# Will this change to a Trainium2 kernel pass its check?

The kernel runs 3 model parts in a row (aimv2, helium, llama1b) on the 8 cores of one Trainium2 chip. It is written with Tile and Bass and kept as a source tree under src/, which a build step joins into one file. The check builds it, runs it in the instruction-level simulator with the race detector on, and compares the outputs with a reference. The source before the change passes.

## The change

~~~diff
--- a/src/aimv2/plan.py
+++ b/src/aimv2/plan.py
@@ -63,7 +63,7 @@
         self.at = {}
         self.lay(ENTRY, arena.ENTRY, arena.ENTRY_KEYS)
         self.lay(TURNED, arena.ENTRY_KEYS, arena.ENTRY_END)
-        self.lay(SQUARE0, arena.RECEIVE + (TILES + 1) * KT * P * 2, arena.RECEIVE_END)
+        self.lay(SQUARE0, arena.RECEIVE + (TILES + 3) * KT * P * 2, arena.RECEIVE_END)
         self.lay(SQUARES, arena.ENTRY_KEYS, arena.ENTRY_END)
         self.lay(WEIGHTS, arena.WEIGHTS1, arena.WEIGHTS1_END)
         self.lay(SOFTMAX, arena.SOFTMAX1, arena.HEADS1)
--- a/src/common/arena.py
+++ b/src/common/arena.py
@@ -25,7 +25,7 @@
 HELIUM = SimpleNamespace(
     norm=(1, 0), raw=((6, 7), (6, 7), (4, 5)), swapped=(4, 5, 7), scores=((6, 7), (6, 7), (4, 5)), weights=(0, 1), project=(2, 5), halves=(7, 6),
 )
-LLAMA1B = SimpleNamespace(chain=3, qkv=2, past=2, values=2, keys=(6, 4, 5, 2))
+LLAMA1B = SimpleNamespace(chain=3, qkv=2, past=2, values=2, keys=(6, 4, 6, 2))
 class Arena:
     def __init__(self, nc, stack):
         self.nc = nc
--- a/src/helium/loads.py
+++ b/src/helium/loads.py
@@ -12,7 +12,10 @@
     return [(raw, raw[:], k.ins[name][:, :].rearrange("(p t) c -> p t c", p=P)) for raw, name in ((b.cosn, "helium_cos"), (b.sinn, "helium_sin"))]
 def load_front(k, b, after):
     low, high = rows(k, b, 0), rows(k, b, 1)
-    k.stream.load("load_helium", [*angles(k, b), low[0], high[0], *low[1:], *high[1:]], after=after)
+    k.stream.load("load_helium", [low[0], high[0], low[1]], after=after)
+def load_rest(k, b, after):
+    low, high = rows(k, b, 0), rows(k, b, 1)
+    k.stream.load("load_helium_r", [low[2], *high[1:], *angles(k, b)], after=after)
 def load_back(k, b, after):
     src = k.ins["helium_w_o"][:, :].rearrange("(k p) c -> p k c", p=P)
     k.stream.load("load_helium_o", pieces(b.wo, b.wo[:], src, 8), after=after)
--- a/src/llama1b/plan.py
+++ b/src/llama1b/plan.py
@@ -53,7 +53,7 @@
         self.lay(TURN_A, rows, rows + 1408)
         self.lay(TURN_B, rows + 2 * 1408, rows + 3 * 1408)
         self.lay(TURNED, rows + 4 * 1408, rows + 4 * 1408 + 704)
-        self.receive(ENTER, arena.RECEIVE + 12 * arena.K, arena.RECEIVE_END)
+        self.receive(ENTER, arena.RECEIVE + 10 * arena.K, arena.RECEIVE_END)
         enter = self.received
         self.lay(TAIL, self.receive(RECEIVE, receive_at, arena.RECEIVE_END), arena.SLAB)
         self.received += enter
--- a/src/schedule.py
+++ b/src/schedule.py
@@ -69,20 +69,18 @@
         (queries, a, 0, 1), (scores, a, 0), (exponents, a, 2),
         (warm, 4, 2), (divide, a, 1), (weights, a, 1), (exponents, a, 3), (warm, 5, 2), (copy, a, 1, dve), (mix, a, 1), (send_mix, a, 1),
         (divide, a, 2), (weights, a, 2), (warm, 6, 1), (copy, a, 2, act), (exponents, a, 0), (mix, a, 2), (send_mix, a, 2),
-        (divide, a, 3), (weights, a, 3), (warm, 5, 2), (copy, a, 3, dve), (mix, a, 3), (send_mix, a, 3),
+        (divide, a, 3), (weights, a, 3), (warm, 5, 2), (copy, a, 3, dve), (mix, a, 3),
         (divide, a, 0), gain(dve, a.wg, range(1)), (warm, 4, 1),
-        (project, a, 1), (send_x1, a, 1), (weights, a, 0), (copy, a, 0, act), gain(dve, a.wg, range(1, 5)), (gains.turn, 4, 2), (mix, a, 0),
-        (project, a, 2), (send_x1, a, 2), gain(dve, a.wg, range(5, 8)), gain(act, a.wu, range(2)),
-        (project, a, 3), (send_x1, a, 3), (send_mix, a, 0), (h_loads.load_front, b, [a.x1s[3]]), gain(act, a.wu, range(2, 4)), (warm, 7, 1),
+        (project, a, 1), (send_x1, a, 1), (send_mix, a, 3), (weights, a, 0), (copy, a, 0, act), gain(dve, a.wg, range(1, 5)), (gains.turn, 4, 2), (mix, a, 0),
+        (project, a, 2), (send_x1, a, 2), (h_loads.load_front, b, [a.x1s[2]]), gain(dve, a.wg, range(5, 8)), gain(act, a.wu, range(4)), (warm, 7, 2),
         (sq, a, 1, dve), gain(dve, a.wu, range(4, 8)),
-        (up, a, 1, 0, range(4)), (sums, a, 1), (roots, a, 1), (up, a, 1, 0, range(4, 8)), (halve, a, 1), (activate, a, 1), (up, a, 1, 1), (multiply, a, 1), (warm, 7, 1),
-        (turn, a, 1), (down, a, 1, dve, act), (send_down, a, 1),
-        (sq, a, 2, dve), (up, a, 2, 0), (h_weights.twice, b), (sums, a, 2), (roots, a, 2), scale(dve, 0, 0, range(4)), (halve, a, 2), (activate, a, 2),
-        (up, a, 2, 1), (sq, a, 3, act), scale(dve, 0, 0, range(4, 8)), (multiply, a, 2), (h_weights.angles, b, (4, 5)), (warm, 2, 3), (turn, a, 2),
-        scale(act, 1, 0, range(4)), scale(dve, 0, 1, range(8)), (warm, 2, 2),
-        (a_fold.run, a, 1), (a_fold.send, a, 1), (project, a, 0), scale(act, 1, 0, range(4, 8)), (down, a, 2, act, act),
-        (send_down, a, 2), (h_weights.add_up, b, 0), (up, a, 3, 0), (sums, a, 3), (roots, a, 3), scale(dve, 1, 1, range(8)),
-        (h_weights.add_up, b, 1), (halve, a, 3), (activate, a, 3), (up, a, 3, 1), (send_x1, a, 0), (multiply, a, 3), (warm, 7, 1),
+        (up, a, 1, 0, range(4)), (sums, a, 1), (roots, a, 1), (up, a, 1, 0, range(4, 8)), (halve, a, 1), (activate, a, 1), (up, a, 1, 1), (multiply, a, 1),
+        (project, a, 3), (turn, a, 1), scale(dve, 0, 0, range(4)), (down, a, 1, dve, act), (send_down, a, 1), (h_loads.load_rest, b, [a.dns[1]]),
+        (sq, a, 2, dve), (up, a, 2, 0), scale(act, 1, 0, range(5)), (sums, a, 2), (roots, a, 2), scale(dve, 0, 0, range(4, 8)), (halve, a, 2), (activate, a, 2),
+        (up, a, 2, 1), (multiply, a, 2), (turn, a, 2), scale(act, 1, 0, range(5, 8)), (h_weights.twice, b), (warm, 2, 3),
+        (a_fold.run, a, 1), (a_fold.send, a, 1), (send_x1, a, 3), (send_mix, a, 0), (h_loads.load_back, b, [a.ys[1]]),
+        (h_weights.add_up, b, 0), scale(dve, 0, 1, range(8)), (h_weights.angles, b, (4, 5)), (down, a, 2, act, act), (send_down, a, 2),
+        scale(dve, 1, 1, range(8)), (h_weights.add_up, b, 1), (warm, 7, 2),
     ]
 def helium(k, a, b, c):
     act, dve = k.act, k.dve
@@ -92,29 +90,28 @@
     swap, values, table, rotate = h_qkv.swap, h_qkv.values, h_norm.table, h_qkv.rotate
     mix = lambda t, h: [(h_att.mix, b, t, h), (h_att.send, b, t, h)]
     return [
-        (sq, a, b, 0, act), (h_loads.load_back, b, [a.zR[0]]), (l_loads.load_queries, c, [a.zR[0]]),
+        (sq, a, b, 0, act), (l_loads.load_queries, c, [a.ys[1]]),
         (products, a, b, 0, 0), (rounded, b, 0, 0), (sums, b, 0), (roots, b, 0), (products, a, b, 0, 1), (swap, b, 0, 0),
         (products, a, b, 0, 2), (rounded, b, 0, 1), (rotate, b, 0, 0), (swap, b, 0, 1), (values, b, 0), (spread, b, 0), (table, b, 0), (rotate, b, 0, 1),
-        (warm, 4, 3),
-        (scores, b, 0, 0), (scores, b, 0, 1), (exponents, b, 0, 0), (exponents, b, 0, 1), (warm, 5, 5),
-        (divide, b, 0, 0), (divide, b, 0, 1), (weights, b, 0, 0, dve), (weights, b, 0, 1, act), (warm, 5, 1), *mix(0, 0), *mix(0, 1), (fold, a, 2), (send_z, a, 2), (turn, a, 3),
-        (down, a, 3, dve, act), (a_up.squares, a, 0, act), (up, a, 0, 0), (a_up.sums, a, 0), (a_up.roots, a, 0), (a_up.halve, a, 0), (a_up.activate, a, 0),
-        (up, a, 0, 1), (send_down, a, 3), (a_up.multiply, a, 0), (a_fold.all_rows, a, 1, act, 3),
-        (h_project.run, a, b, 0), (l_loads.load_front, c, [b.mixb[0]]), (l_enter.send, b, c),
+        (a_project.run, a, 0), (a_up.squares, a, 3, act), (warm, 5, 1),
+        (scores, b, 0, 0), (scores, b, 0, 1), (exponents, b, 0, 0), (exponents, b, 0, 1), (up, a, 3, 0),
+        (divide, b, 0, 0), (divide, b, 0, 1), (weights, b, 0, 0, dve), (weights, b, 0, 1, act), (a_up.sums, a, 3), (a_up.roots, a, 3), *mix(0, 0), *mix(0, 1), (fold, a, 2), (send_z, a, 2),
+        (a_up.halve, a, 3), (a_up.activate, a, 3), (up, a, 3, 1), (a_project.send, a, 0), (a_up.multiply, a, 3), (turn, a, 3), (down, a, 3, dve, act), (send_down, a, 3),
+        (h_project.run, a, b, 0), (l_loads.load_front, c, [b.mixb[0]]), (l_enter.send, b, c), (a_fold.all_rows, a, 1, act, 3), (l_qkv.tables, c),
         (sq, a, b, 1, dve), (products, a, b, 1, 0), (rounded, b, 1, 0), (sums, b, 1), (roots, b, 1),
         (products, a, b, 1, 1), (swap, b, 1, 0), (products, a, b, 1, 2), (rounded, b, 1, 1), (rotate, b, 1, 0), (swap, b, 1, 1), (values, b, 1),
         (spread, b, 1), (table, b, 1), (rotate, b, 1, 1), (fold, a, 3), (send_z, a, 3),
-        (scores, b, 1, 0), (scores, b, 1, 1), (turn, a, 0), (l_qkv.tables, c),
+        (scores, b, 1, 0), (scores, b, 1, 1),
         (exponents, b, 1, 0), (exponents, b, 1, 1), (l_enter.turn, c), (l_enter.gain, c),
-        (l_loads.load_cache, c, "k", [0, 1], [c.xR]), (l_loads.load_cache, c, "v", [0, 1], [c.xR]), (l_loads.load_back, c, [c.xR]),
+        (l_loads.load_cache, c, "k", [0, 1], [c.xR, a.ys[3]]), (l_loads.load_cache, c, "v", [0, 1], [c.xR]), (l_loads.load_back, c, [c.xR]),
         (l_qkv.products, c, 0), (l_enter.sums, c), (l_enter.roots, c), (l_qkv.scale_tables, c), (divide, b, 1, 0), (divide, b, 1, 1),
-        (l_qkv.products, c, 1), (l_qkv.rotate, c), (weights, b, 1, 0, act), (weights, b, 1, 1, act), *mix(1, 0), *mix(1, 1), keys[0], keys[1],
+        (l_qkv.products, c, 1), (a_up.squares, a, 0, act), (l_qkv.rotate, c), (weights, b, 1, 0, act), (weights, b, 1, 1, act), (up, a, 0, 0), (a_up.sums, a, 0), *mix(1, 0), *mix(1, 1), (a_up.roots, a, 0), (a_up.halve, a, 0), (a_up.activate, a, 0), (up, a, 0, 1), (a_up.multiply, a, 0), keys[0], keys[1],
         (l_scores.spread, c), keys[2], keys[3], (sq, a, b, 2, dve), (products, a, b, 2, 0), (l_scores.scores, c), (rounded, b, 2, 0), (products, a, b, 2, 1), (sums, b, 2), (roots, b, 2), (l_scores.exponents, c),
         (swap, b, 2, 0), (products, a, b, 2, 2), (rounded, b, 2, 1), (rotate, b, 2, 0), (values, b, 2), (spread, b, 2), (swap, b, 2, 1), (table, b, 2), (l_scores.divide, c),
         (rotate, b, 2, 1),
         (h_project.send, b, 0), (outputs.store_y0, a, 1), (outputs.store_y1, b, 0), (l_mix.turn, c), (scores, b, 2, 0), (scores, b, 2, 1), (exponents, b, 2, 0), (exponents, b, 2, 1),
         (l_mix.values, c), (l_mix.lift, c), (l_mix.send, c), (divide, b, 2, 0), (weights, b, 2, 0, act), (divide, b, 2, 1), *mix(2, 0), (weights, b, 2, 1, dve), *mix(2, 1),
-        (down, a, 0, act, act), (send_down, a, 0), (a_fold.all_rows, a, 2, dve, 1),
+        (turn, a, 0), (down, a, 0, act, act), (send_down, a, 0), (a_fold.all_rows, a, 2, dve, 1),
         (h_project.run, a, b, 1), (h_project.send, b, 1), (outputs.store_y0, a, 2), (h_project.run_first, a, b, 2),
         (l_project.run, b, c), (outputs.send_y2, c), (h_project.run_second, b, 2), (h_project.run_half, b, 2, 0), (h_project.send_half, b, 0), (h_project.run_half, b, 2, 1), (h_project.send_half, b, 1),
         (fold, a, 0), (a_fold.rows, a, 0), (a_fold.send_rows, a, 0),
~~~

## Review

The change moves arena offsets in two plan.py files, one PSUM bank of LLAMA1B.keys, the helium loads, and the order of steps in src/schedule.py. Which steps stand in the order before the change, and how does the file put the lists of the kernels together?

~~~text
$ cat -n src/schedule.py | sed -n '1,80p'
1	from contextlib import ExitStack
2	from src import outputs
3	from src.aimv2 import attention as a_att
4	from src.aimv2 import fold as a_fold
5	from src.aimv2 import loads as a_loads
6	from src.aimv2 import mlp_down as a_down
7	from src.aimv2 import mlp_up as a_up
8	from src.aimv2 import norm as a_norm
9	from src.aimv2 import plan as a_plan
10	from src.aimv2 import project as a_project
11	from src.aimv2 import qkv as a_qkv
12	from src.common import arena, consts, exchange, gains
13	from src.common.core import Core
14	from src.common.play import CUT, play
15	from src.common.warm import warm
16	from src.helium import attention as h_att
17	from src.helium import loads as h_loads
18	from src.helium import norm as h_norm
19	from src.helium import plan as h_plan
20	from src.helium import project as h_project
21	from src.helium import qkv as h_qkv
22	from src.helium import weights as h_weights
23	from src.llama1b import cache as l_cache
24	from src.llama1b import enter as l_enter
25	from src.llama1b import loads as l_loads
26	from src.llama1b import mix as l_mix
27	from src.llama1b import plan as l_plan
28	from src.llama1b import project as l_project
29	from src.llama1b import qkv as l_qkv
30	from src.llama1b import scores as l_scores
31	def run(tc, ins, outs):
32	    with ExitStack() as stack:
33	        k = Core(tc, ins, outs, stack)
34	        a = a_plan.Plan(k.arena)
35	        b = h_plan.Plan(k.arena, a.receive_end)
36	        c = l_plan.Plan(k.arena, b.work_end, b.receive_end)
37	        k.gains = gains.Gains(k.arena, k.consts.end, arena.CONSTS_END)
38	        with exchange.opened(tc, a.received + b.received + c.received, 32) as k.exchange, tc.manual_schedule():
39	            play(k, "enter", enter(k, a, b, c))
40	            play(k, "aimv2", aimv2(k, a, b, c))
41	            play(k, "helium", helium(k, a, b, c))
42	def enter(k, a, b, c):
43	    dve = k.dve
44	    turn, copy, squares = a_norm.turn, a_norm.copy, a_norm.squares
45	    return [
46	        (a_loads.load_entry, a),
47	        (consts.first,), (warm, 7, 3), CUT,
48	        (consts.rest,), (h_weights.constants, b), CUT,
49	        (a_loads.load_mlp, a), (a_loads.load_own, a), (h_project.load_own, b),
50	        (warm, 7, 6), (turn, a, 0), (copy, a, 0, dve), (squares, a, 0), (warm, 7, 1), CUT,
51	        (gains.turn, 7, 1), (warm, 7, 1), CUT,
52	        (turn, a, 1), (copy, a, 1, dve), (squares, a, 1), (turn, a, 2), (copy, a, 2, dve), (squares, a, 2), (warm, 7, 1),
53	        (turn, a, 3), (copy, a, 3, dve), (squares, a, 3), (warm, 7, 4), (a_norm.roots, a),
54	    ]
55	def aimv2(k, a, b, c):
56	    act, dve = k.act, k.dve
57	    scores, exponents, copy, mix, send_mix = a_att.scores, a_att.exponents, a_att.copy, a_att.mix, a_att.send
58	    divide, weights = a_att.divide, a_att.weights
59	    project, send_x1 = a_project.run, a_project.send
60	    gain = lambda lane, w, tiles: (a_up.gains, a, lane, w, tiles)
61	    scale = lambda lane, half, part, tiles: (h_weights.scale, b, lane, half, part, tiles)
62	    sq, up, sums, roots = a_up.squares, a_up.products, a_up.sums, a_up.roots
63	    halve, activate, multiply, turn, down, send_down = a_up.halve, a_up.activate, a_up.multiply, a_up.turn, a_down.run, a_down.send
64	    queries, keys, values = a_qkv.copy_queries, a_qkv.copy_keys, a_qkv.copy_values
65	    return [
66	        (a_qkv.gains_qk, a), (a_qkv.gains_v, a), (a_norm.diagonals, a), (a_qkv.products_qk, a),
67	        (a_qkv.products_v, a, range(6)), (queries, a, 1, 1), (keys, a), (queries, a, 2, 2),
68	        (scores, a, 1), (a_qkv.products_v, a, (6, 7)), (scores, a, 2), (scores, a, 3), (exponents, a, 1), (values, a),
69	        (queries, a, 0, 1), (scores, a, 0), (exponents, a, 2),
70	        (warm, 4, 2), (divide, a, 1), (weights, a, 1), (exponents, a, 3), (warm, 5, 2), (copy, a, 1, dve), (mix, a, 1), (send_mix, a, 1),
71	        (divide, a, 2), (weights, a, 2), (warm, 6, 1), (copy, a, 2, act), (exponents, a, 0), (mix, a, 2), (send_mix, a, 2),
72	        (divide, a, 3), (weights, a, 3), (warm, 5, 2), (copy, a, 3, dve), (mix, a, 3), (send_mix, a, 3),
73	        (divide, a, 0), gain(dve, a.wg, range(1)), (warm, 4, 1),
74	        (project, a, 1), (send_x1, a, 1), (weights, a, 0), (copy, a, 0, act), gain(dve, a.wg, range(1, 5)), (gains.turn, 4, 2), (mix, a, 0),
75	        (project, a, 2), (send_x1, a, 2), gain(dve, a.wg, range(5, 8)), gain(act, a.wu, range(2)),
76	        (project, a, 3), (send_x1, a, 3), (send_mix, a, 0), (h_loads.load_front, b, [a.x1s[3]]), gain(act, a.wu, range(2, 4)), (warm, 7, 1),
77	        (sq, a, 1, dve), gain(dve, a.wu, range(4, 8)),
78	        (up, a, 1, 0, range(4)), (sums, a, 1), (roots, a, 1), (up, a, 1, 0, range(4, 8)), (halve, a, 1), (activate, a, 1), (up, a, 1, 1), (multiply, a, 1), (warm, 7, 1),
79	        (turn, a, 1), (down, a, 1, dve, act), (send_down, a, 1),
80	        (sq, a, 2, dve), (up, a, 2, 0), (h_weights.twice, b), (sums, a, 2), (roots, a, 2), scale(dve, 0, 0, range(4)), (halve, a, 2), (activate, a, 2),
~~~

Lines 31 to 80 showed the old order up to the second aimv2 tile and the one exchange that the three plans share. The receive_end of one plan feeds the next. Where in src/common/arena.py do RECEIVE, RECEIVE_END, ENTRY_KEYS and the LLAMA1B keys banks lie, and who shares those banks?

~~~text
$ cat -n src/common/arena.py | sed -n '1,80p'
1	from types import SimpleNamespace
2	from src.common.types import BF16, F32, P
3	SLAB = 207 * 1024
4	BANKS = 8
5	K = 1024
6	ENTRY, ENTRY_KEYS, ENTRY_END = 0, 16 * K, 24 * K
7	WEIGHTS1, WEIGHTS1_END = 24 * K, 49 * K
8	WORK1, WORK1_END = 49 * K, 88 * K
9	SOFTMAX1 = WORK1
10	HEADS1 = WORK1 + 8 * K
11	HIDDEN1, HIDDEN1_END = WORK1 + 12 * K, WORK1 + 12 * K + 7040
12	DOWN1 = WORK1_END - 11 * K
13	WEIGHTS2, WEIGHTS2_END = 88 * K, 112 * K
14	TWIN2, TWIN2_END = WEIGHTS2 + 8 * K, WEIGHTS2 + 16 * K
15	WORK2, WORK2_END = 112 * K, 132 * K
16	CONSTS, CONSTS_END = 132 * K, 136 * K
17	RECEIVE, RECEIVE_END = 136 * K, 206 * K
18	assert RECEIVE_END <= SLAB
19	AIMV2 = SimpleNamespace(
20	    rows=(0, 1, 2, 3), q=4, k=5, v=6, table=7,
21	    scores=(0, 1, 2, 3), weights=(4, 7), mix=(5, 6), project=(7, 1, 2, 3),
22	    gate=(4, 4, 6, 4), up=(5, 5, 7, 5), hidden=(0, 1), third=(4, 4, 6, 4), down=((6, 7), (2, 3), (2, 3), (2, 3)),
23	    fold=(2, 6, 2, 2), out=(2, 3, 3, 3),
24	)
25	HELIUM = SimpleNamespace(
26	    norm=(1, 0), raw=((6, 7), (6, 7), (4, 5)), swapped=(4, 5, 7), scores=((6, 7), (6, 7), (4, 5)), weights=(0, 1), project=(2, 5), halves=(7, 6),
27	)
28	LLAMA1B = SimpleNamespace(chain=3, qkv=2, past=2, values=2, keys=(6, 4, 5, 2))
29	class Arena:
30	    def __init__(self, nc, stack):
31	        self.nc = nc
32	        self.slab = stack.enter_context(nc.sbuf_tensor("slab", [P, SLAB // 2], BF16))
33	        self.base = nc.sbuf_base - SLAB
34	        self.bank = [stack.enter_context(nc.psum_tensor(f"bank{i}", [P, 512], F32)) for i in range(BANKS)]
35	        self.used = {}
36	    def place(self, name, shape, dtype, at, end=SLAB):
37	        size = 2 if dtype == BF16 else 4
38	        for n in shape[1:]:
39	            size *= n
40	        assert at % 64 == 0 and at + size <= end, (name, at, size, end)
41	        tensor = self.nc.alloc_sbuf_tensor_at(name, list(shape), dtype, offset=self.base + at)
42	        self.used[name] = (at, at + size)
43	        return tensor, -(-(at + size) // 64) * 64
44	    def lay(self, places, at, end, prefix=""):
45	        out = {}
46	        for name, (shape, dtype) in places.items():
47	            out[name], at = self.place(prefix + name, shape, dtype, at, end)
48	        return out, at
49	def wide(bank):
50	    return bank.bitcast(BF16)
~~~

The lines of src/schedule.py named a_plan.Plan as the first layout. Which names lie in which byte ranges in src/aimv2/plan.py, and how far does its receive area reach against the moved SQUARE0?

~~~text
$ cat -n src/aimv2/plan.py | sed -n '1,80p'
1	from src.aimv2.config import HIDDEN, KT, PARTS, STEP, TILES, TOKENS
2	from src.common import arena
3	from src.common.places import Places, per
4	from src.common.types import BF16, CORES, F32, P
5	ENTRY = {
6	    **per(TILES, "x", [P, KT * P], BF16),
7	    **per(2, "junk", [P, KT * P], BF16),
8	    "diag": ([P, 2, TILES, P], BF16),
9	    "table": ([P, TOKENS], F32),
10	}
11	TURNED = {"hT": ([P, KT, TOKENS], BF16)}
12	SQUARE = ([P, KT, P], BF16)
13	SQUARE0 = {"sq0": SQUARE}
14	SQUARES = {f"sq{t}": SQUARE for t in range(1, TILES)}
15	WEIGHTS = {
16	    **per(PARTS, "w1", [P, 2, STEP, P], BF16),
17	    "w1v": ([P, KT, P], BF16),
18	    "wo": ([P, KT, P], BF16),
19	    "wg": ([P, KT, HIDDEN], BF16),
20	    "wu": ([P, KT, HIDDEN], BF16),
21	    "wd": ([P, 3, KT * P], BF16),
22	}
23	SOFTMAX = {**per(TILES, "P", [P, TOKENS], BF16), **per(TILES, "PT", [P, TILES, P], BF16)}
24	HEADS = {
25	    "qT": ([P, TOKENS], BF16),
26	    "kT": ([P, TOKENS], BF16),
27	    "v": ([P, TILES, P], BF16),
28	}
29	ROWS = {
30	    **per(2, "tanh", [P, HIDDEN], F32),
31	    **per(2, "gate", [P, HIDDEN], F32),
32	    **per(2, "hid", [P, HIDDEN], BF16),
33	}
34	WORK = {
35	    "xs": ([P, TILES, P], BF16),
36	    **per(TILES, "mixs", [P, P], BF16),
37	    **per(TILES, "x1f", [P, P], F32),
38	    **per(TILES, "x1s", [P, P], BF16),
39	    **per(TILES, "ys", [P, P], BF16),
40	    **per(TILES, "yn", [P, P], BF16),
41	    "ssq": ([P, TILES], F32),
42	    "r": ([P, TILES], F32),
43	    "high": ([P, TILES], BF16),
44	    "low": ([P, TILES], F32),
45	    **per(TILES, "nmax", [P, 1], F32),
46	    **per(TILES, "rsum", [P, 1], F32),
47	    **per(TILES, "rinv", [P, 1], F32),
48	    **per(TILES, "mean", [P, 1], F32),
49	    **per(TILES, "rh", [P, 1], F32),
50	    **per(TILES, "c", [P, 1], F32),
51	}
52	DOWN = {**per(TILES, "dns", [P, KT, P], BF16), **per(TILES, "hidT", [P, 3, P], BF16)}
53	RECEIVE = {
54	    **per(TILES, "mixR", [P, CORES, P], BF16),
55	    **per(TILES, "x1R", [P, CORES, P], BF16),
56	    **per(TILES, "dnR", [P, CORES, P], BF16),
57	    **per(TILES - 1, "zR", [P, CORES, P], BF16),
58	    **per(TILES, "yN", [P, CORES, P], BF16),
59	}
60	class Plan(Places):
61	    def __init__(self, arena_):
62	        super().__init__(arena_, "a_")
63	        self.at = {}
64	        self.lay(ENTRY, arena.ENTRY, arena.ENTRY_KEYS)
65	        self.lay(TURNED, arena.ENTRY_KEYS, arena.ENTRY_END)
66	        self.lay(SQUARE0, arena.RECEIVE + (TILES + 1) * KT * P * 2, arena.RECEIVE_END)
67	        self.lay(SQUARES, arena.ENTRY_KEYS, arena.ENTRY_END)
68	        self.lay(WEIGHTS, arena.WEIGHTS1, arena.WEIGHTS1_END)
69	        self.lay(SOFTMAX, arena.SOFTMAX1, arena.HEADS1)
70	        self.lay(HEADS, arena.HEADS1, arena.HIDDEN1)
71	        self.lay(ROWS, arena.HIDDEN1, arena.HIDDEN1_END)
72	        self.lay(WORK, arena.HIDDEN1_END, arena.DOWN1)
73	        self.lay(DOWN, arena.DOWN1, arena.WORK1_END)
74	        self.receive_end = self.receive(RECEIVE, arena.RECEIVE, arena.RECEIVE_END)
~~~

The lines of src/schedule.py gave c its start from b.work_end and b.receive_end. Where does src/llama1b/plan.py put ENTER after the shift from 12 K to 10 K, and what else lies there?

~~~text
$ cat -n src/llama1b/plan.py | sed -n '1,80p'
1	from src.common import arena
2	from src.common.places import Places, per
3	from src.common.types import BF16, CORES, F32, P
4	from src.llama1b.config import GROUP, HEAD, HEADS, KT, OUT, PAIRS, PAST, QUARTERS, ROWS, SEQS, TILES
5	CACHE = {
6	    **per(2, "kc", [P, SEQS // 2, TILES, HEAD], BF16),
7	    "keysT": ([P, PAIRS, PAST], BF16),
8	    "vc": ([P, SEQS, TILES, HEAD], BF16),
9	}
10	FRONT_A = {"wq": ([P, KT, HEADS * HEAD], BF16)}
11	FRONT_B = {"wkv": ([P, 2, KT, HEAD], BF16)}
12	BACK = {"wo": ([P, KT, OUT], BF16)}
13	EARLY = {
14	    "cosn": ([P, 32], BF16),
15	    "sinn": ([P, 32], BF16),
16	    "ownT": ([SEQS, QUARTERS, P], BF16),
17	    "mixq": ([P, QUARTERS, HEAD], BF16),
18	    "trigr": ([P, 2, 2, 32], F32),
19	}
20	TURN_A = {"turnA": ([P, HEADS + 1, HEAD], F32), "vnew": ([SEQS, HEAD], BF16)}
21	TURN_B = {"turnB": ([P, HEADS + 1, HEAD], F32), "knew": ([P, SEQS], BF16)}
22	TURNED = {"turned": ([P, HEADS + 1, HEAD], BF16)}
23	SPREAD = {
24	    "spread": ([P, PAIRS * GROUP], BF16),
25	    "trig": ([P, 2, 2, 32], F32),
26	    "vparts": ([P, HEAD], BF16),
27	}
28	TAIL = {
29	    "sq": ([P, KT, SEQS], BF16),
30	    "xg": ([P, KT, GROUP], BF16),
31	    "weights": ([P, PAST + SEQS], BF16),
32	    "weightsT": ([P, TILES, ROWS], BF16),
33	    "mixs": ([P, 2, SEQS], BF16),
34	    "ys": ([SEQS, OUT], BF16),
35	    "mean": ([P, 1], F32),
36	    "r": ([P, 1], F32),
37	    "nmax": ([P, 3], F32),
38	    "rsum": ([P, 3], F32),
39	    "rinv": ([P, 1], F32),
40	}
41	ENTER = {"xR": ([SEQS, CORES, OUT], BF16)}
42	RECEIVE = {"mixR": ([P, CORES, 2, SEQS], BF16), "yN": ([SEQS, CORES, OUT], BF16)}
43	class Plan(Places):
44	    def __init__(self, arena_, work_at, receive_at):
45	        super().__init__(arena_, "l_")
46	        self.at = {}
47	        self.lay(CACHE, arena.ENTRY, arena.ENTRY_END)
48	        self.lay(FRONT_A, arena.TWIN2, arena.TWIN2_END)
49	        self.lay(SPREAD, self.lay(FRONT_B, arena.WEIGHTS1, arena.WEIGHTS1 + 4 * arena.K), arena.WEIGHTS1 + 6 * arena.K)
50	        self.lay(BACK, arena.RECEIVE, arena.RECEIVE + 8 * arena.K)
51	        self.lay(EARLY, work_at, arena.WORK2_END)
52	        rows = arena.HIDDEN1
53	        self.lay(TURN_A, rows, rows + 1408)
54	        self.lay(TURN_B, rows + 2 * 1408, rows + 3 * 1408)
55	        self.lay(TURNED, rows + 4 * 1408, rows + 4 * 1408 + 704)
56	        self.receive(ENTER, arena.RECEIVE + 12 * arena.K, arena.RECEIVE_END)
57	        enter = self.received
58	        self.lay(TAIL, self.receive(RECEIVE, receive_at, arena.RECEIVE_END), arena.SLAB)
59	        self.received += enter
~~~

ENTER moves from RECEIVE + 12 K to RECEIVE + 10 K, SQUARE0 from tile slot 5 to slot 7 after RECEIVE, and the aimv2 receive list is mixR, x1R, dnR, zR, yN. The change calls k.stream.load with a new name, load_helium_r, and new after lists. What does src/common/core.py do with the stream and with a busy bank?

~~~text
$ cat -n src/common/core.py | sed -n '1,80p'
1	from src.common.arena import Arena
2	from src.common.consts import Consts
3	from src.common.lanes import Lanes
4	from src.common.stream import Stream
5	class Core(Lanes):
6	    def __init__(self, tc, ins, outs, stack):
7	        super().__init__(tc)
8	        self.nc, self.ins, self.outs = tc.nc, ins, outs
9	        self.arena = Arena(tc.nc, stack)
10	        self.bank = self.arena.bank
11	        self.consts = Consts(self.arena, self.touched)
12	        self.stream = Stream(tc)
13	        self.exchange = None
14	        self.held, self.busy = {}, set()
15	    def take(self, lane, *names):
16	        self.wait_for(lane, *names)
17	        for name in names:
18	            if isinstance(name, int):
19	                assert name not in self.busy, f"bank {name} is still in use"
20	                self.busy.add(name)
21	    def wait_for(self, lane, *names):
22	        assert not self.busy & set(names), f"of banks {names} one is still in use"
23	        lane.wait(*(self.held.get(name) for name in names))
24	    def give(self, mark, *names):
25	        for name in names:
26	            self.held[name] = mark
27	            self.busy.discard(name)
28	        return mark
~~~

The plans gave shapes partly by names. Which values do KT, TILES, OUT, SEQS and the like have in the config files of src/?

~~~text
$ grep -rnE '^(KT|TILES|OUT|SEQS|HEADS|HEAD|PAIRS|PAST|GROUP|ROWS|QUARTERS|OUT_KT|PAIR|HIDDEN|PARTS|STEP|TOKENS|CORES|P)\b.*=' src
src/aimv2/config.py:1:TOKENS, WIDTH, HEAD, HIDDEN = 512, 1024, 128, 352
src/aimv2/config.py:2:TILES = TOKENS // 128
src/aimv2/config.py:4:KT = WIDTH // 128
src/aimv2/config.py:5:PARTS, STEP = 2, 4
src/aimv2/plan.py:24:HEADS = {
src/aimv2/plan.py:29:ROWS = {
src/common/types.py:8:P = 128
src/common/types.py:9:CORES = 8
src/llama1b/config.py:1:SEQS, WIDTH, HEAD, HEADS, PAST = 16, 2048, 64, 4, 512
src/llama1b/config.py:2:KT = 16
src/llama1b/config.py:3:TILES = PAST // 128
src/llama1b/config.py:4:PAIRS = SEQS // 2
src/llama1b/config.py:5:QUARTERS = 4
src/llama1b/config.py:7:ROWS = SEQS * HEADS
src/llama1b/config.py:9:OUT = 256
src/helium/config.py:1:TOKENS, HEAD, HEADS = 384, 128, 2
src/helium/config.py:2:TILES = TOKENS // 128
src/helium/config.py:3:KT = 8
src/helium/config.py:4:PAIR = 2
src/helium/config.py:5:OUT = 256
src/helium/config.py:6:OUT_KT = 16
~~~

core.py asserts that a bank is not taken while busy. How does src/common/stream.py order loads and which queue do they share?

~~~text
$ cat -n src/common/stream.py | sed -n '1,80p'
1	RING = 12
2	class Stream:
3	    def __init__(self, tc):
4	        self.tc, self.nc = tc, tc.nc
5	        self.ring = [tc.alloc_semaphore(f"load{i}") for i in range(RING)]
6	        self.next = 0
7	    def load(self, name, loads, queue="sync", after=(), cap=None):
8	        done, count, engine = {}, {}, getattr(self.nc, queue)
9	        with self.tc.tile_critical(name=name, done=done):
10	            if after:
11	                engine.keepalive_nop([engine.lower_ap(t[:]) for t in after])
12	                done[self.ring[self.next % RING], 16] = [t[:] for t in after]
13	            for tensor, dst, src in loads:
14	                i = self.next % RING
15	                self.next += 1
16	                count[i] = count.get(i, 0) + 16
17	                engine.dma_start(dst, src, **({"max_dma_last_dim": cap} if cap else {})).then_inc(self.ring[i], 16)
18	                done.setdefault((self.ring[i], count[i]), []).append(tensor[:])
19	def pieces(tensor, dst, src, step):
20	    n = dst.shape[1]
21	    return [(tensor, dst[:, i : min(i + step, n)], src[:, i : min(i + step, n)]) for i in range(0, n, step)]
~~~

What is the rest of the old order in src/schedule.py, with the tail of the helium list?

~~~text
$ cat -n src/schedule.py | sed -n '80,125p'
80	        (sq, a, 2, dve), (up, a, 2, 0), (h_weights.twice, b), (sums, a, 2), (roots, a, 2), scale(dve, 0, 0, range(4)), (halve, a, 2), (activate, a, 2),
81	        (up, a, 2, 1), (sq, a, 3, act), scale(dve, 0, 0, range(4, 8)), (multiply, a, 2), (h_weights.angles, b, (4, 5)), (warm, 2, 3), (turn, a, 2),
82	        scale(act, 1, 0, range(4)), scale(dve, 0, 1, range(8)), (warm, 2, 2),
83	        (a_fold.run, a, 1), (a_fold.send, a, 1), (project, a, 0), scale(act, 1, 0, range(4, 8)), (down, a, 2, act, act),
84	        (send_down, a, 2), (h_weights.add_up, b, 0), (up, a, 3, 0), (sums, a, 3), (roots, a, 3), scale(dve, 1, 1, range(8)),
85	        (h_weights.add_up, b, 1), (halve, a, 3), (activate, a, 3), (up, a, 3, 1), (send_x1, a, 0), (multiply, a, 3), (warm, 7, 1),
86	    ]
87	def helium(k, a, b, c):
88	    act, dve = k.act, k.dve
89	    scores, exponents, divide, weights, keys = h_att.scores, h_att.exponents, h_att.divide, h_att.weights, l_cache.steps(k, c)
90	    up, turn, down, send_down, fold, send_z = a_up.products, a_up.turn, a_down.run, a_down.send, a_fold.run, a_fold.send
91	    sq, products, sums, roots, rounded, spread = h_norm.squares, h_qkv.products, h_norm.sums, h_norm.roots, h_qkv.rounded, h_norm.spread
92	    swap, values, table, rotate = h_qkv.swap, h_qkv.values, h_norm.table, h_qkv.rotate
93	    mix = lambda t, h: [(h_att.mix, b, t, h), (h_att.send, b, t, h)]
94	    return [
95	        (sq, a, b, 0, act), (h_loads.load_back, b, [a.zR[0]]), (l_loads.load_queries, c, [a.zR[0]]),
96	        (products, a, b, 0, 0), (rounded, b, 0, 0), (sums, b, 0), (roots, b, 0), (products, a, b, 0, 1), (swap, b, 0, 0),
97	        (products, a, b, 0, 2), (rounded, b, 0, 1), (rotate, b, 0, 0), (swap, b, 0, 1), (values, b, 0), (spread, b, 0), (table, b, 0), (rotate, b, 0, 1),
98	        (warm, 4, 3),
99	        (scores, b, 0, 0), (scores, b, 0, 1), (exponents, b, 0, 0), (exponents, b, 0, 1), (warm, 5, 5),
100	        (divide, b, 0, 0), (divide, b, 0, 1), (weights, b, 0, 0, dve), (weights, b, 0, 1, act), (warm, 5, 1), *mix(0, 0), *mix(0, 1), (fold, a, 2), (send_z, a, 2), (turn, a, 3),
101	        (down, a, 3, dve, act), (a_up.squares, a, 0, act), (up, a, 0, 0), (a_up.sums, a, 0), (a_up.roots, a, 0), (a_up.halve, a, 0), (a_up.activate, a, 0),
102	        (up, a, 0, 1), (send_down, a, 3), (a_up.multiply, a, 0), (a_fold.all_rows, a, 1, act, 3),
103	        (h_project.run, a, b, 0), (l_loads.load_front, c, [b.mixb[0]]), (l_enter.send, b, c),
104	        (sq, a, b, 1, dve), (products, a, b, 1, 0), (rounded, b, 1, 0), (sums, b, 1), (roots, b, 1),
105	        (products, a, b, 1, 1), (swap, b, 1, 0), (products, a, b, 1, 2), (rounded, b, 1, 1), (rotate, b, 1, 0), (swap, b, 1, 1), (values, b, 1),
106	        (spread, b, 1), (table, b, 1), (rotate, b, 1, 1), (fold, a, 3), (send_z, a, 3),
107	        (scores, b, 1, 0), (scores, b, 1, 1), (turn, a, 0), (l_qkv.tables, c),
108	        (exponents, b, 1, 0), (exponents, b, 1, 1), (l_enter.turn, c), (l_enter.gain, c),
109	        (l_loads.load_cache, c, "k", [0, 1], [c.xR]), (l_loads.load_cache, c, "v", [0, 1], [c.xR]), (l_loads.load_back, c, [c.xR]),
110	        (l_qkv.products, c, 0), (l_enter.sums, c), (l_enter.roots, c), (l_qkv.scale_tables, c), (divide, b, 1, 0), (divide, b, 1, 1),
111	        (l_qkv.products, c, 1), (l_qkv.rotate, c), (weights, b, 1, 0, act), (weights, b, 1, 1, act), *mix(1, 0), *mix(1, 1), keys[0], keys[1],
112	        (l_scores.spread, c), keys[2], keys[3], (sq, a, b, 2, dve), (products, a, b, 2, 0), (l_scores.scores, c), (rounded, b, 2, 0), (products, a, b, 2, 1), (sums, b, 2), (roots, b, 2), (l_scores.exponents, c),
113	        (swap, b, 2, 0), (products, a, b, 2, 2), (rounded, b, 2, 1), (rotate, b, 2, 0), (values, b, 2), (spread, b, 2), (swap, b, 2, 1), (table, b, 2), (l_scores.divide, c),
114	        (rotate, b, 2, 1),
115	        (h_project.send, b, 0), (outputs.store_y0, a, 1), (outputs.store_y1, b, 0), (l_mix.turn, c), (scores, b, 2, 0), (scores, b, 2, 1), (exponents, b, 2, 0), (exponents, b, 2, 1),
116	        (l_mix.values, c), (l_mix.lift, c), (l_mix.send, c), (divide, b, 2, 0), (weights, b, 2, 0, act), (divide, b, 2, 1), *mix(2, 0), (weights, b, 2, 1, dve), *mix(2, 1),
117	        (down, a, 0, act, act), (send_down, a, 0), (a_fold.all_rows, a, 2, dve, 1),
118	        (h_project.run, a, b, 1), (h_project.send, b, 1), (outputs.store_y0, a, 2), (h_project.run_first, a, b, 2),
119	        (l_project.run, b, c), (outputs.send_y2, c), (h_project.run_second, b, 2), (h_project.run_half, b, 2, 0), (h_project.send_half, b, 0), (h_project.run_half, b, 2, 1), (h_project.send_half, b, 1),
120	        (fold, a, 0), (a_fold.rows, a, 0), (a_fold.send_rows, a, 0),
121	        (a_fold.all_rows, a, 3, dve, 0), (outputs.close,), (outputs.store_last, a, b, c),
122	    ]
~~~

The change takes up, squares and multiply of tiles 3 and 0 to new places. Which banks, tiles and waits does src/aimv2/mlp_up.py use per tile?

~~~text
$ cat -n src/aimv2/mlp_up.py | sed -n '1,80p'
1	from src.aimv2.config import EPS, GAIN_M, HID, HIDDEN, KT, STAT, turn_of
2	from src.common import norms
3	from src.common.arena import AIMV2, wide
4	from src.common.types import ACT, ALU, P
5	GATE, UP, TURN = AIMV2.gate, AIMV2.up, AIMV2.hidden
6	def gains(k, p, lane, w, tiles):
7	    for i in tiles:
8	        g = k.consts.gains1[:, GAIN_M + i : GAIN_M + i + 1]
9	        if lane is k.act:
10	            n = lane.add(k.nc.scalar.activation(w[:, i, :], w[:, i, :], ACT.Copy, scale=g))
11	        else:
12	            n = lane.add(lane.engine.tensor_scalar(w[:, i, :], w[:, i, :], g, None, ALU.mult))
13	        p.at["gained", id(w), i] = n
14	    lane.over(w)
15	def squares(k, p, t, lane):
16	    p.at["squared", t] = norms.square(k, lane, p.sq[t][:], p.x1R[t][:])
17	    lane.over(p.x1R[t], p.sq[t])
18	def products(k, p, t, part, tiles=range(KT)):
19	    nc, (number, w) = k.nc, ((GATE[t], p.wg), (UP[t], p.wu))[part]
20	    bank = k.bank[number]
21	    if tiles[0] == 0:
22	        k.take(k.pe, number)
23	    for j in tiles:
24	        k.pe.wait(p.at.get(("gained", id(w), j)))
25	        inst = nc.tensor.matmul(bank[:, 0:HIDDEN], p.x1R[t][:, j, :], w[:, j, :], start=j == 0, stop=j == KT - 1)
26	    p.at["multiplied", t, part] = k.pe.add(inst)
27	    k.pe.over(p.x1R[t], w, bank)
28	def sums(k, p, t):
29	    p.at["summed", t] = norms.sums(k, TURN[turn_of(t) % 2], p.sq[t], STAT, p.at["squared", t])
30	def roots(k, p, t):
31	    p.at["rooted", t] = norms.root(k, TURN[turn_of(t) % 2], p.mean[t], p.rh[t], 4 * EPS, p.at["summed", t])
32	def halve(k, p, t):
33	    k.dve.wait(p.at["rooted", t])
34	    p.at["halved", t] = k.dve.add(k.nc.vector.scalar_tensor_tensor(p.c[t][:], p.rh[t][:], 2.0, p.rh[t][:], ALU.mult, ALU.mult))
35	    k.dve.over(p.rh[t], p.c[t])
36	def activate(k, p, t):
37	    nc, i = k.nc, turn_of(t) % 2
38	    gate = k.bank[GATE[t]]
39	    k.take(k.act, ("tanh", i))
40	    k.act.wait(p.at["multiplied", t, 0], p.at["rooted", t])
41	    n = k.act.add(nc.scalar.activation(p.tanh[i][:], gate[:, 0:HIDDEN], ACT.Tanh, scale=p.rh[t][:]))
42	    k.act.over(p.rh[t])
43	    k.take(k.dve, ("gate", i))
44	    k.dve.wait(n)
45	    n = k.dve.add(nc.vector.scalar_tensor_tensor(p.gate[i][:], p.tanh[i][:], 1.0, gate[:, 0:HIDDEN], ALU.add, ALU.mult))
46	    p.at["gated", t] = k.give(n, GATE[t], ("tanh", i))
47	    k.dve.over(gate, p.tanh[i], p.gate[i])
48	def multiply(k, p, t):
49	    nc, i = k.nc, turn_of(t) % 2
50	    up = k.bank[UP[t]]
51	    k.take(k.dve, ("hid", i))
52	    k.dve.wait(p.at["multiplied", t, 1], p.at["gated", t], p.at["halved", t])
53	    for j, (first, w) in enumerate(HID):
54	        cols = slice(first, first + w)
55	        n = k.dve.add(nc.vector.scalar_tensor_tensor(p.hid[i][:, cols], up[:, cols], p.c[t][:], p.gate[i][:, cols], ALU.mult, ALU.mult))
56	        p.at["hidden", t, j] = n
57	    k.give(n, UP[t], ("gate", i))
58	    k.dve.over(up, p.gate[i], p.c[t], p.hid[i])
59	def turn(k, p, t):
60	    nc, i = k.nc, turn_of(t) % 2
61	    for j, (first, w) in enumerate(HID):
62	        number = (TURN[i], TURN[1 - i], AIMV2.third[t])[j]
63	        out = wide(k.bank[number])[0:w, 0:P]
64	        k.take(k.pe, number)
65	        k.pe.wait(p.at["hidden", t, j])
66	        n = k.pe.add(nc.tensor.transpose(out, p.hid[i][:, first : first + w], k.consts.ident[:]))
67	        k.act.wait(n)
68	        p.at["turned", t, j] = k.give(k.act.add(nc.scalar.copy(p.hidT[t][0:w, j, :], out)), number)
69	        k.act.over(k.bank[number], p.hidT[t])
70	    k.give(n, ("hid", i))
71	    k.pe.over(p.hid[i])
~~~

mlp_up.py gives bank GATE at activate and UP at multiply. What do scale, twice, add_up and angles in src/helium/weights.py read and wait for, now that their order moved?

~~~text
$ cat -n src/helium/weights.py | sed -n '1,80p'
1	from src.common.types import ACT, ALU, P
2	from src.helium.config import GAIN, HEADS, KT, PAIR, TILES
3	Q = HEADS * P
4	def queries(b, j, h):
5	    m, u = divmod(j, PAIR)
6	    return b.wq[:, m, u * Q + h * P : u * Q + (h + 1) * P]
7	def key_or_value(b, j, which):
8	    m, u = divmod(j, PAIR)
9	    at = (which * PAIR + u) * P
10	    return b.wkv[:, m, at : at + P]
11	def scale(k, b, lane, half, part, tiles):
12	    tensor = ((b.wq, b.wkv), (b.tq, b.tkv))[half][part]
13	    k.take(lane, "gains2")
14	    for i in tiles:
15	        m, u = divmod(i, PAIR)
16	        gain = GAIN + 2 * i + half
17	        g = k.consts.gains2[:, gain : gain + 1]
18	        w = tensor[:, m, :].rearrange("p (s u c) -> p s u c", s=2, u=PAIR)[:, :, u, :] if part else tensor[:, m, u * Q : (u + 1) * Q]
19	        if lane is k.act:
20	            n = lane.add(k.nc.scalar.activation(w, w, ACT.Copy, scale=g))
21	        else:
22	            n = lane.add(k.nc.vector.tensor_scalar(w, w, g, None, ALU.mult))
23	        b.at["scaled", half, part, i] = n
24	    lane.over(tensor)
25	def add_up(k, b, part):
26	    low, high = ((b.wq, b.tq), (b.wkv, b.tkv))[part]
27	    for m in range(KT // PAIR):
28	        k.dve.wait(*(b.at.get(("scaled", half, part, PAIR * m + u)) for half in range(2) for u in range(PAIR)))
29	        n = k.dve.add(k.nc.vector.tensor_tensor(low[:, m, :], low[:, m, :], high[:, m, :], ALU.add))
30	        for u in range(PAIR):
31	            b.at["added", part, PAIR * m + u] = n
32	    k.dve.over(low, high)
33	def twice(k, b):
34	    for i, raw in enumerate((b.cosn, b.sinn)):
35	        for s in range(2):
36	            n = k.pool.add(k.nc.gpsimd.tensor_copy(b.twice[:, i, :, :, s], raw[:]))
37	    b.at["twice"] = n
38	    k.pool.over(b.cosn, b.sinn, b.twice)
39	def angles(k, b, numbers):
40	    nc = k.nc
41	    k.pe.wait(b.at["twice"])
42	    for i, number in enumerate(numbers):
43	        bank = k.bank[number]
44	        k.take(k.pe, number)
45	        for t in range(TILES):
46	            source = b.twice[:, i, t, :, :].rearrange("p i s -> p (i s)")
47	            inst = nc.tensor.matmul(bank[:, t : TILES * P : TILES], source, k.consts.ident[:], start=t == 0, stop=t == TILES - 1)
48	        n = k.pe.add(inst)
49	        k.pe.over(b.twice)
50	        k.act.wait(n)
51	        n = k.act.add(nc.scalar.copy(b.angles[:, i, :], bank[:, 0 : TILES * P]))
52	        k.give(n, number, "angles")
53	        k.act.over(bank, b.angles)
54	def constants(k, b):
55	    k.pool.add(k.nc.gpsimd.memset(b.onesf[:], 1.0))
56	    k.pool.over(b.onesf)
~~~

stream.py reuses 12 ring semaphores, with counts starting anew at each load. Which pieces does src/helium/loads.py put in rows and in each load, and do the two new loads together cover the old list?

~~~text
$ cat -n src/helium/loads.py | sed -n '1,40p'
1	from src.common.stream import pieces
2	from src.common.types import P
3	from src.helium.config import HEADS, PAIR
4	def rows(k, b, half):
5	    (wq, wkv), first = ((b.wq, b.wkv), 0) if half == 0 else ((b.tq, b.tkv), 1024)
6	    loads = []
7	    for w, at, n, name in ((wq, 0, HEADS * P, "q"), (wkv, 0, P, "k"), (wkv, PAIR * P, P, "v")):
8	        src = k.ins[f"helium_w_{name}"][first : first + 1024, :].rearrange("(p m u) c -> p m (u c)", p=P, u=PAIR)
9	        loads.append((w, w[:, :, at : at + PAIR * n], src))
10	    return loads
11	def angles(k, b):
12	    return [(raw, raw[:], k.ins[name][:, :].rearrange("(p t) c -> p t c", p=P)) for raw, name in ((b.cosn, "helium_cos"), (b.sinn, "helium_sin"))]
13	def load_front(k, b, after):
14	    low, high = rows(k, b, 0), rows(k, b, 1)
15	    k.stream.load("load_helium", [*angles(k, b), low[0], high[0], *low[1:], *high[1:]], after=after)
16	def load_back(k, b, after):
17	    src = k.ins["helium_w_o"][:, :].rearrange("(k p) c -> p k c", p=P)
18	    k.stream.load("load_helium_o", pieces(b.wo, b.wo[:], src, 8), after=after)
~~~

helium rows lists queries, keys, values in index 0 to 2, so the two new loads cover low[0..2] and high[0..2]. LLAMA1B.keys changes bank 5 to bank 6 at its third entry. How do the keys steps in src/llama1b/cache.py use the four banks of LLAMA1B.keys, now 6, 4, 6, 2, and what do they wait for?

~~~text
$ cat -n src/llama1b/cache.py | sed -n '1,60p'
1	from src.common.arena import LLAMA1B, wide
2	from src.common.types import P
3	from src.llama1b.config import HEAD, PAIRS, SEQS, TILES
4	BANKS = LLAMA1B.keys
5	def turn(k, c, first, number, lane, copy):
6	    nc, bank, half = k.nc, k.bank[number], c.kc[first // (PAIRS // 2)]
7	    k.take(k.pe, number)
8	    out = wide(bank)[:].rearrange("p (j t c) -> p j t c", j=2, t=TILES)
9	    for j in range(2):
10	        for t in range(TILES):
11	            for s in range(2):
12	                keys = half[:, (2 * (first + j) + s) % (SEQS // 2), t, :]
13	                inst = nc.tensor.transpose(out[s * HEAD : (s + 1) * HEAD, j, t, :], keys, k.consts.ident[:])
14	    n = k.pe.add(inst)
15	    k.pe.over(half)
16	    lane.wait(n)
17	    dst = c.keysT[:, first : first + 2, :].rearrange("p j (t c) -> p j t c", t=TILES)
18	    c.at["keys", first] = k.give(lane.add(copy(dst, out)), number)
19	    lane.over(bank, c.keysT)
20	def steps(k, c):
21	    act, dve = (k.act, k.nc.scalar.copy), (k.dve, k.nc.vector.tensor_copy)
22	    return [(turn, c, 2 * i, BANKS[i], *(act, act, dve, dve)[i]) for i in range(4)]
~~~

The bank holds in cache.py give each key bank at its copy. The lines do not show how a ring semaphore is freed. That point stays open and is weighed as unlikely to fail. The place, bank and order hazards come out closed or likely closed.

## Verdict

1. The change moves project, squares and up of aimv2 tiles 3 and 0 later, splits the helium load, moves SQUARE0, ENTER and one key bank.
2. Places: x1R starts at RECEIVE + 8 K, 2 K per tile. ENTER (SEQS rows, 4 K) now covers 10 K to 14 K, x1R[1] and x1R[2]; sq0 covers 14 K to 16 K, x1R[3]. xR and sq0 do not overlap. Tiles 1 and 2 are multiplied in the aimv2 list, before the mixb[0] send that the peers need for l_enter.send. sq0 is written after up of tile 3, sections later.
3. Rows: tile 0 uses index 1 of tanh, gate and hid; turnA, turnB and turned lie on index 0, whose last aimv2 user, turn of tile 3, now comes before l_qkv.
4. Banks: gate 4 is busy until activate. The helium mixes between use 6 and 7, weights 0 and 1, the fold 2. Key bank 6 is given at each copy (cache.py line 18).
5. Loads: front and rest cover the old eight; wq and tq are in front, before their first scale.
6. Heaviest: ring semaphores used again by the two loads, and Tile's tracking of overlapping tensors. Neither was read in lib/, so both stay open; likely harmless.

Forecast: passes.

## The check

~~~text
tile_stack_aimv2_helium_llama1b.py: 45 modules, 1743 lines
Relative error of output 0 in the simulator: 3.684e-03
Relative error of output 1 in the simulator: 6.046e-03
Relative error of output 2 in the simulator: 7.658e-03
1 passed
~~~

## What the pass rests on

The check passed with all three errors below 1e-2, so the new places and orders hold. ENTER now avoids x1R[3], which up of tile 3 reads after the mixb[0] send. Which lines of lib/concourse/tile.py name shared_outs, a peer or a barrier?

~~~text
$ grep -rnE 'shared_outs|overlap|peer|barrier|remote write|handshake' lib/concourse/tile.py
(library or docs, not printed)
~~~

The place of ENTER is then the guard to remove. Does the race detector report a peer's write of l_xR over a_x1R3 once ENTER is back at 12 K?

ENTER at RECEIVE + 10 K keeps l_xR, which the peers write, off a_x1R3 at 14 K to 16 K. A peer's l_enter.send needs this core's mixb[0] send, yet up of tile 3, part 1, reads x1R3 after that send, so nothing seems to order the two. With ENTER at 12 K, l_xR covers x1R2 and x1R3, and the kernel should fail with a data race between the remote write and the PE read.

~~~diff
--- a/src/llama1b/plan.py
+++ b/src/llama1b/plan.py
@@ -53,7 +53,7 @@
         self.lay(TURN_A, rows, rows + 1408)
         self.lay(TURN_B, rows + 2 * 1408, rows + 3 * 1408)
         self.lay(TURNED, rows + 4 * 1408, rows + 4 * 1408 + 704)
-        self.receive(ENTER, arena.RECEIVE + 10 * arena.K, arena.RECEIVE_END)
+        self.receive(ENTER, arena.RECEIVE + 12 * arena.K, arena.RECEIVE_END)
         enter = self.received
         self.lay(TAIL, self.receive(RECEIVE, receive_at, arena.RECEIVE_END), arena.SLAB)
         self.received += enter
~~~

The build should pass. The race detector should then stop the run with a RaceCondition between a peer's broadcast into l_xR and the matmuls that read a_x1R3 in up of tile 3.

~~~text
tile_stack_aimv2_helium_llama1b.py: 45 modules, 1743 lines
E   concourse.bass_interp.WorkerRaceCondition: Worker process crashed during simulation: 1 (exit code 1), 2 (exit code 1), 3 (exit code 1), 4 (exit code 1), 5 (exit code 1), 6 (exit code 1), 7 (exit code 1), 8 (exit code 1)
E   Worker 1 raised bass_rust.RaceCondition: Multi-core race on timed_kernel/l_xR_326: prior op issued by core 0, current op issued by core 7 (detected on core 0)
E   WRITE(timed_kernel/l_xR_326) without proper synchronization with prior op READ(timed_kernel/a_x1R3_210) which is core 0 PE instruction #414, but this WRITE is only synchronized with core 0 PE instructions through #398.
E   Prior Instruction I-1532 :  PE Matmult wait:S[pe]>=93 out=[dt.float32@bank5_set:[[512, 128], [1, 352]]] in=[dt.bfloat16@timed_kernel/a_wu_127_set+2464:[[2816, 128], [1, 352]], dt.bfloat16@timed_kernel/a_x1R3_210_set+896:[[1024, 128], [1, 128]]] start_tensor_calc=False stop_tensor_calc=True tile_size=(128, 128) tile_position=(0, 0)  update:S[pe]++1 layer=timed_kernel
E   Current Instruction I-1638 :  PL RemoteDMABroadcastHostgenTriggerAnt wait:S[collective_8_88]>=16 out=[dt.bfloat16@timed_kernel/l_xR_326_set:[[2048, 16], [1, 2048]]] in=[dt.bfloat16@timed_kernel/h_ys0_246_set+256:[[512, 16], [1, 256]]] contiguous_bytes=512 remote_sem=133 remote_sem_name=collective_16_88 local_sem_update=SyncUpdate(sync_type='semaphore', id=117, ant_name='collective_0_88', update_mode='sem-add-imm', update_value=16, update_reg=None) src_stride_d=0 src_stride_i=524288 src_stride_j=0 dst_stride_s=512 dst_stride_i=262144 dst_stride_j=0 dim_i=16 dim_j=1 dst_shared=False cce=0 cce_dtype=0 replica_group_size=8 port_peer_only=False  layer=timed_kernel
E   Prior READ AP: PhysicalAccessPattern(ap=[[1024, 128], [1, 128]], offset=896, dtype=dt.bfloat16, dynamic_ap_info=None, memref='timed_kernel/a_x1R3_210', memsetref='timed_kernel/a_x1R3_210_set', shape_register=None, bass_ap=None)
E   Current WRITE AP: PhysicalAccessPattern(ap=[[2048, 16], [1, 256]], offset=1792, dtype=dt.bfloat16, dynamic_ap_info=None, memref='timed_kernel/l_xR_326', memsetref='timed_kernel/l_xR_326_set', shape_register=None, bass_ap=None)
E   Shadow view of prior READ:618
E   Shadow view of current WRITE:858
E   Prior Instruction Traceback:
E     File "test_sim_stack_aimv2_helium_llama1b.py", line 1161, in test_tile_stack_aimv2_helium_llama1b
E       _rtest()
E     File "test_sim_stack_aimv2_helium_llama1b.py", line 867, in test_tile_stack_aimv2_helium_llama1b
E       _ret = tile_stack_aimv2_helium_llama1b_kernel(tc, ins, outs)
E     File "src/main.py:14, in tile_stack_aimv2_helium_llama1b_kernel
E       schedule__run(tc, ins, outs)
E     File "src/schedule.py:41, in schedule__run
E       common_play__play(k, "helium", schedule__helium(k, a, b, c))
E     File "src/common/play.py:17, in common_play__play
E       flush()
E     File "src/common/play.py:10, in flush
E       fn(k, *args)
E     File "src/aimv2/mlp_up.py:25, in aimv2_mlp_up__products
E       inst = nc.tensor.matmul(bank[:, 0:aimv2_config__HIDDEN], p.x1R[t][:, j, :], w[:, j, :], start=j == 0, stop=j == aimv2_config__KT - 1)
E   Current Instruction Traceback:
E     File "test_sim_stack_aimv2_helium_llama1b.py", line 1161, in test_tile_stack_aimv2_helium_llama1b
E       _rtest()
E     File "test_sim_stack_aimv2_helium_llama1b.py", line 867, in test_tile_stack_aimv2_helium_llama1b
E       _ret = tile_stack_aimv2_helium_llama1b_kernel(tc, ins, outs)
E     File "src/main.py:14, in tile_stack_aimv2_helium_llama1b_kernel
E       schedule__run(tc, ins, outs)
E     File "src/schedule.py:41, in schedule__run
E       common_play__play(k, "helium", schedule__helium(k, a, b, c))
E     File "src/common/play.py:18, in common_play__play
E       step[0](k, *step[1:])
E     File "src/llama1b/enter.py:7, in llama1b_enter__send
E       k.exchange.gather(c.xR[:], b.ys[0][1 : 2 * llama1b_config__SEQS : 2, :], "R b c -> S b R c")
E     File "src/common/exchange.py:17, in gather
E       self.broadcast(received, sent, repeat=pattern, sizes=sizes or None)
E     File "src/common/exchange.py:12, in broadcast
...
E       trigger = self.tc.nc.gpsimd.remote_dma_broadcast_einops(
E     File "concourse/bass.py", line 830, in remote_dma_broadcast_einops
E   (The other workers' errors are in this exception's `raised`, and on stderr.)
1 failed
~~~

## Why

In src/llama1b/plan.py the change moves ENTER to RECEIVE + 10 K, so l_xR covers a_x1R1 and a_x1R2, whose up products stand in the aimv2 list. Tile 3's up part 1, which reads a_x1R3, now stands after the mixb[0] send. With ENTER alone put back at 12 K, l_xR covered a_x1R3, and the race detector raised RaceCondition: core 7's broadcast into l_xR was synchronized with core 0's PE only through #398, while the read was #414. The runs do not isolate the moves of sq0 and key bank 6, the split load or the other reorderings. In these versions, l_xR held where the up products of the x1R tiles under it all preceded the mixb[0] send, and failed where one of them came after it.

Read before the verdict: src/schedule.py:1-80, src/common/arena.py:1-80, src/aimv2/plan.py:1-80, src/llama1b/plan.py:1-80, src/common/core.py:1-80, src/common/stream.py:1-80, src/schedule.py:80-125, src/aimv2/mlp_up.py:1-80, src/helium/weights.py:1-80, src/helium/loads.py:1-40, src/llama1b/cache.py:1-60.
